# Will this change to a Trainium2 kernel pass its check?

The kernel runs 3 model parts in a row (jina, sd15, granite350) on the 8 cores of one Trainium2 chip. It is written with Tile and Bass and kept as a source tree under src/, which a build step joins into one file. The check builds it, runs it in the instruction-level simulator with the race detector on, and compares the outputs with a reference. The source before the change passes.

## The change

~~~diff
--- a/src/common/consts.py
+++ b/src/common/consts.py
@@ -29,7 +29,7 @@
             k.pool.then(nc.gpsimd.tensor_tensor(out=out, in0=out, in1=k.ident[:size, n * i : n * i + n], op=ALU.add))
     odd = k.stack4.rearrange("p (i w) -> p w i", w=2)[:, 1]
     k.consts_in = k.pool.mark(nc.gpsimd.tensor_copy(out=k.odd4, in_=odd))
-def vectors(k, names, row):
+def vectors(k, names, row, lane=None):
     ticks, first = [], row
     for name, n, width in names:
         src = k.ins[name][:]
@@ -37,7 +37,7 @@
         k.col[name] = row
         for a, b, r in ((0, full * width, full), (full * width, n, 1 if rest else 0)):
             if r:
-                ticks.append(k.stream.load(k.flat[row : row + r, : (b - a) // r], src[a:b].rearrange("(r c) -> r c", r=r), (k.flat_clear,)))
+                ticks.append(k.stream.load(k.flat[row : row + r, : (b - a) // r], src[a:b].rearrange("(r c) -> r c", r=r), (k.flat_clear,), lane))
                 row += r
     return first, row, ticks
 def turn_vectors(k, loaded):
--- a/src/common/stream.py
+++ b/src/common/stream.py
@@ -4,22 +4,23 @@
         self.k, self.n = k, 0
         self.sems = [k.tc.alloc_semaphore(f"load_{i}") for i in range(DEPTH)]
         self.count = [0] * DEPTH
-    def _turn(self, after):
+    def _turn(self, lane, after):
         i = self.n % DEPTH
         self.n += 1
-        self.k.sp.wait(*after)
+        lane.wait(*after)
         if self.count[i]:
-            self.k.sp.wait((self.sems[i], self.count[i]))
+            lane.wait((self.sems[i], self.count[i]))
         self.count[i] += 16
         return self.sems[i], self.count[i]
     def hold(self, *ticks):
         self.k.sp.wait(*ticks)
-    def load(self, out, in_, after=()):
-        sem, n = self._turn(after)
-        self.k.nc.sync.dma_start(out=out, in_=in_).then_inc(sem, 16)
+    def load(self, out, in_, after=(), lane=None):
+        lane = lane or self.k.sp
+        sem, n = self._turn(lane, after)
+        lane.eng.dma_start(out=out, in_=in_).then_inc(sem, 16)
         return sem, n
     def load_by_rank(self, out, source, after=()):
-        sem, n = self._turn(after)
+        sem, n = self._turn(self.k.sp, after)
         for arm in self.k.nc.sync.switch_core_id(n=128):
             self.k.nc.sync.dma_start(out=out, in_=source(arm.logical % 8)).then_inc(sem, 16)
         return sem, n
--- a/src/granite/ffn.py
+++ b/src/granite/ffn.py
@@ -25,10 +25,10 @@
     ticks = [k.dve.mark(nc.vector.scalar_tensor_tensor(out=g.ghn[:, lo:hi], in0=g.gx2[:, lo:hi], scalar=st.ap[:N, 15:16], in1=g.gg_m[:, lo:hi],
                                                        op0=ALU.mult, op1=ALU.mult)) for lo, hi in HALVES]
     st.free = (ticks[-1],)
-    k.pool.wait(ticks[-1])
-    g.x2_in = k.pool.mark(nc.gpsimd.tensor_scalar(out=g.gx2, in0=g.gx2, scalar1=0.25, scalar2=None, op0=ALU.mult))
     yield
     g.h2_in = turned_halves(k, g.ghn, lambda b: g.gh2T[:, 4 * b : 4 * b + 4, :], [(t,) for t in ticks], KT, N)[1]
+    k.act.wait(ticks[-1])
+    g.x2_in = k.act.mark(nc.scalar.activation(out=g.gx2, in_=g.gx2, func=ACTF.Copy, scale=0.25))
     yield
 def up(k, b):
     nc, g = k.nc, k.g
--- a/src/granite/loads.py
+++ b/src/granite/loads.py
@@ -1,12 +1,11 @@
 from src.common.base import rows
 from src.granite.config import E, G
-def caches(k, after):
+def cache(k, n, after):
     g, st = k.g, k.stream
-    g.in_ = {}
-    for n in ("k", "v"):
-        src = k.ins[f"granite350_{n}_past"][:, 0].rearrange("(i w) (p s) e -> s w p i e", s=2, w=2)
-        g.in_[n] = [st.load(getattr(g, f"g{n}c")[:, :, s, E * w : E * w + E], src[s, w], after=after) for s in range(2) for w in range(2)]
-    g.in_["cs"] = [st.load(g.gcs[:, i, :], k.ins[f"granite350_{n}"][0, :].partition_broadcast(64), after=after) for i, n in enumerate(("cos", "sin"))]
+    src = k.ins[f"granite350_{n}_past"][:, 0].rearrange("(i w) (p s) e -> s w p i e", s=2, w=2)
+    g.in_[n] = [st.load(getattr(g, f"g{n}c")[:, :, s, E * w : E * w + E], src[s, w], after=after) for s in range(2) for w in range(2)]
+def turns(k, after):
+    k.g.in_["cs"] = [k.stream.load(k.g.gcs[:, i, :], k.ins[f"granite350_{n}"][0, :].partition_broadcast(64), after=after) for i, n in enumerate(("cos", "sin"))]
 def projections(k, after):
     g, st = k.g, k.stream
     g.in_["qkv"] = [st.load(g.gwqkv[:, :, a:b], rows(k.ins[f"granite350_w_{n}"]), after=after) for n, a, b in (("q", 0, 256), ("k", 256, 320), ("v", 320, 384))]
--- a/src/granite/plan.py
+++ b/src/granite/plan.py
@@ -3,9 +3,9 @@
 from src.granite.config import D, E, FM, G, KT, N, PAIRS, S, X
 PLAN = (
     ("keep", "gx", [N, X], BF), ("keep", "grm", [128, KT, N], BF), ("keep", "grs", [N, D], BF),
-    ("gcache", "gkc", [128, PAIRS, 2, 2 * E], BF), ("gcache", "gvc", [128, PAIRS, 2, 2 * E], BF), ("gcache", "gcs", [N, 2, 32], BF),
+    ("gcache", "gkc", [128, PAIRS, 2, 2 * E], BF), ("gturn", "gvc", [128, PAIRS, 2, 2 * E], BF), ("gcache", "gcs", [N, 2, 32], BF),
     ("gcache", "grot", [N, 2, 2, 32], F32),
-    ("gturn", "gkT", [128, PAIRS, S + 2], BF),
+    ("gcache", "gkT", [128, PAIRS, S + 2], BF),
     ("gqkv", "gwqkv", [128, KT, 384], BF), ("gqkv", "gqb", [128, 2, 16, 128], BF),
     ("gact", "gxn", [N, X], BF), ("gact", "gxT", [128, 5, N], BF), ("gcache", "gt1", [N, 5, 2, 32], F32), ("gcache", "gt2", [N, 5, 2, 32], F32),
     ("gact", "gqd", [N, 5, 2, E], BF), ("gact", "gvn", [N, E], BF), ("gact", "gvx", [128, 2, 128], BF), ("gact", "gst", [128, 2, 8], F32),
@@ -17,6 +17,7 @@
 )
 def rings(k):
     g = k.g
+    g.in_ = {}
     g.st, g.p, g.act = (Ring(g, n, split(2)) for n in ("gst", "gp", "gact"))
     g.weights_in = [None] * 2
 
--- a/src/jina/loads.py
+++ b/src/jina/loads.py
@@ -17,17 +17,16 @@
     order = np.array(order, np.float32).reshape(2, 1, T)
     table = k.nc.inline_tensor(order, name="jina_order")
     query = k.nc.inline_tensor(np.ascontiguousarray(-order[:, 0, :OWN].reshape(2, 3, 128).transpose(0, 2, 1)), name="jina_query")
+    k.first_vectors = vectors(k, FIRST, 0, k.act)
     for half, out, weights in ((0, j.jx, "vk"), (1, j.jx_other, "q")):
         for a, n in ((0, 1), (1, 2)):
             j.x_in += [st.load_by_rank(out[:, a : a + n, :], x_rows(k, half, a, n))] * n
-            if half == 0:
-                take(weights[a])
+        for w in weights:
+            take(w)
         if half == 0:
-            k.first_vectors = vectors(k, FIRST, 0)
             j.posk_row = st.load_by_rank(quadrants(j.jposk), lambda me: table[me % 2, 0, :].partition_broadcast(4), (k.rows_clear,))
             j.posq_in = st.load_by_rank(j.jposq, lambda me: query[me % 2])
             j.slope_row = st.load(j.jslope[:, 0:3], ins["jina_slope"][:].partition_broadcast(128))
-    take("q")
 def small(k):
     j, st = k.j, k.stream
     for n in ("g_a", "b_a"):
--- a/src/schedule.py
+++ b/src/schedule.py
@@ -20,33 +20,31 @@
     loads.small(k)
     k.vectors = consts.vectors(k, jconfig.VECTORS + sconfig.VECTORS + gconfig.VECTORS, 64)
     loads.later(k)
-    consts.warm(k, 8)
+    consts.warm(k, 9)
 def project(k):
     j = k.j
     qkv.tile(k, 0)
-    consts.warm(k, 10)
-    for t in (1, 2):
-        qkv.tile(k, t)
-        qkv.values(k, t - 1)
+    consts.warm(k, 14)
+    qkv.tile(k, 1)
+    qkv.tile(k, 2)
+    consts.warm(k, 6)
+    qkv.values(k, 0)
     consts.turn_vectors(k, k.first_vectors)
     qkv.prepare(k)
+    qkv.values(k, 1)
     attend.positions(k)
+    qkv.values(k, 2)
     qkv.keys(k, 0)
-    gaps = [attend.gaps(k, 0)]
+    qkv.tile(k, 3)
+    gaps = [attend.gaps(k, t) for t in range(3)]
     j.made = [attend.bias(k, gaps[0], hd) for hd in range(3)]
-    for t in (3, 4, 5):
+    for t in (4, 5):
         qkv.tile(k, t)
         qkv.values(k, t - 1)
     qkv.keys(k, 1)
     qkv.queries(k, 0, 128)
     heads = iter([(t, hd) for hd in range(3) for t in (1, 2)])
     j.ahead = lambda n: j.made.extend(attend.bias(k, gaps[t], hd) for t, hd in [next(heads) for _ in range(n)])
-    def filler():
-        qkv.values(k, 5)
-        qkv.queries(k, 128, 384)
-        consts.turn_vectors(k, k.vectors)
-        gaps.extend(attend.gaps(k, t) for t in (1, 2))
-    return filler
 def last(k):
     return tuple((lane.sem, lane.n) for lane in (k.pe, k.act, k.dve, k.pool))
 def others(k):
@@ -76,19 +74,20 @@
             keys.turned(k, i, k.dve if i % 2 else k.act, after)
         k.arena.use(k, "main")
     return go
-def jina(k, filler):
+def jina(k):
     j, s, port, f = k.j, k.s, k.port, hands(k)
-    steps(attend.first_tile(k, filler), None, None, None, lambda: j.ahead(3))
+    steps(attend.first_tile(k, lambda: qkv.values(k, 5)), None, None, None, lambda: j.ahead(3), None, None, f("0:3"), None, None, f("0:3"))
+    qkv.queries(k, 128, 384)
+    consts.turn_vectors(k, k.vectors)
     k.arena.use(k, "main")
     k.stream.hold(port["jm0"].here())
     loads.last(k)
     s.w_in = {}
     sloads.take(k, ("g_a", "b_a", "wk", "wq", "wv", "wo"))
+    f("4:10")()
+    j.ga_in, j.ba_in = (consts.spread_row(k, getattr(j, f"j{n}"), j.w_in[n]) for n in ("g_a", "b_a"))
     f("4:8")()
-    j.ga_in, j.ba_in = (consts.spread_row(k, getattr(j, f"j{n}"), j.w_in[n]) for n in ("g_a", "b_a"))
-    f("4:5")()
-    steps(proj.tile(k, 0), None, None, None, f("4:3"), None, f("0:2"))
-    k.nc.scalar.preload_act_table_set(GELU)
+    steps(proj.tile(k, 0), None, None, None, lambda: (k.nc.scalar.preload_act_table_set(GELU), f("4:4")()), None, f("0:3"))
     steps(ffn.up(k, (0,)))
     k.nc.scalar.preload_act_table_set(EXP)
     f("1:0")()
@@ -96,14 +95,14 @@
     steps(ffn.down(k, 0))
     j.gm_in, j.bm_in = (consts.spread_row(k, getattr(j, f"j{n}"), j.w_in[n]) for n in ("g_m", "b_m"))
     sloads.spread(k, "g_a", "b_a")
-    f("3:6 3:5 3:6")()
-    steps(finish.tiles(k, (0,), j.jy0), f("2:4"), None, None, f("0:6"))
-    steps(first.normed(k, j.y_in), f("0:6"))
+    f("3:8 3:8 3:10")()
+    steps(finish.tiles(k, (0,), j.jy0), f("2:8"), None, None, f("0:8"))
+    steps(first.normed(k, j.y_in), f("0:10"))
     k.stream.hold(port["js0"].here())
     sloads.take(k, ("mem", "wck", "wcv"), (j.q_in, j.k_in, j.v_in))
     sloads.take(k, ("g_c", "b_c"))
     sloads.biases(k)
-    f("4:6 4:4 4:4 2:4")()
+    f("4:8 4:8 4:8 2:6")()
 def sd15(k):
     j, s, port, f = k.j, k.s, k.port, hands(k)
     turned = first.turned(k, port["sh"].here())
@@ -111,40 +110,44 @@
     k.stream.hold(port["sh"].here())
     sloads.take(k, ("wcq", "wco", "g_m", "b_m", "wgate"))
     sloads.spread(k, "g_c", "b_c")
-    f("0:4")()
+    f("0:5")()
     kT = sattend.keys(k, (*turned, s.w_in["wk"]))
     qT = sattend.queries(k, s.swq, (*turned, s.w_in["wq"]))
     v = sattend.values(k, (*turned, s.w_in["wv"]))
-    f("0:2")()
-    steps(sattend.attend(k, port["srm"], s.skT, lambda r: s.sv[:, r, :], 256, (kT, qT, v), s.smix, s.srm), f("0:14"))
+    f("0:3")()
+    steps(sattend.attend(k, port["srm"], s.skT, lambda r: s.sv[:, r, :], 256, (kT, qT, v), s.smix, s.srm), f("0:18"))
     send(k, port["y0"], ONE, finish.moves_rows(k, (0,), j.jy0), senders=8)
     sattend.memory(k)
     k.back.until(38)
     attended = last(k)
-    f("2:6 2:4")()
+    f("2:8 2:10")()
     k.stream.hold(port["srm"].here())
+    gloads.cache(k, "k", attended + tuple(port[p].gone() for p in ("jm0", "jm1", "jm2")))
     sloads.take(k, ("wup", "wdown"))
-    gloads.caches(k, attended + tuple(port[p].gone() for p in ("jm0", "jm1", "jm2")))
+    gloads.turns(k, attended)
     sloads.spread(k, "g_m", "b_m")
     steps(output.output(k, port["srm"], s.srm, s.swo, "sd15_b_o", s.sx, (s.sg_c, [s.gc_in]), (s.sb_c, [s.bc_in]), (port["sx"].here(), s.w_in["wo"], s.w_in["b_o"])),
-          f("0:8"), f("1:6 1:0"), f("0:3"))
+          f("0:10"), f("1:8 1:0"), f("0:3"))
     qT = sattend.queries(k, s.swcq, (*s.hT_in, s.w_in["wcq"]))
-    f("0:3")()
-    steps(sattend.attend(k, port["src"], s.skTm, lambda r: s.svm, 128, (qT, s.mem_in), s.smixc, s.src), f("0:8"), f("1:0"))
-    f("2:8 2:8")()
+    f("0:4")()
+    steps(sattend.attend(k, port["src"], s.skTm, lambda r: s.svm, 128, (qT, s.mem_in), s.smixc, s.src), f("0:12"), f("1:0"))
+    f("2:4")()
+    turn(k, attended, 0, 1, 2, 3)()
+    f("2:10")()
     k.stream.hold(port["src"].here())
     steps(output.output(k, port["src"], s.src, s.swco, "sd15_b_co", s.sx2, (s.sg_m, [s.gm_in]), (s.sb_m, [s.bm_in]), (s.x2_in, s.w_in["wco"], s.w_in["b_co"])),
-          f("0:8"), f("1:6 1:0"), f("0:3"))
-    turning = last(k)
-    k.nc.scalar.preload_act_table_set(GELU)
+          f("0:10"), lambda: (k.nc.scalar.preload_act_table_set(GELU), f("1:8 1:0")()), f("0:3"))
+    crossed = last(k)
     steps(sffn.up(k))
+    turn(k, attended, 4, 5)()
     sffn.down(k)
+    gloads.cache(k, "v", crossed)
     f("1:0")()
     projected = last(k)
     gloads.projections(k, projected)
     keys.clear_queries(k, projected)
     keys.rotation(k)
-    f("3:0")()
+    f("3:4")()
     k.stream.hold(port["srs"].here())
     gloads.output(k, last(k))
     odd, rows = sffn.total(k, port["srs"].here())
@@ -153,27 +156,28 @@
     keys.gain(k)
     f("4:0")()
     k.nc.scalar.preload_act_table_set(EXP)
-    turn(k, turning, 0, 1, 2, 3)()
-    j.up_over = last(k)
+    turn(k, attended, 6, 7)()
+    over = last(k)
     for n in ("gate", "up"):
-        gloads.ffn(k, n, j.up_over)
+        gloads.ffn(k, n, over)
 def granite(k):
     j, port, f = k.j, k.port, hands(k)
-    steps(gqkv.project(k, port["gx"].here()), turn(k, (), 4, 5), turn(k, (), 6, 7))
-    steps(gqkv.rotate(k), f("2:0"))
+    steps(gqkv.project(k, port["gx"].here()), f("0:8"), f("0:4"))
+    steps(gqkv.rotate(k), f("0:6"), f("0:2"))
     gqkv.new_values(k)
     got = [gattend.scores(k, t) for t in range(2)]
-    steps(gattend.weights(k, 0, *got[0]), f("2:0"))
-    steps(gattend.weights(k, 1, *got[1]), f("2:0"))
+    steps(gattend.weights(k, 0, *got[0]))
+    steps(gattend.weights(k, 1, *got[1]), f("0:4"))
     gattend.mixing(k)
-    gloads.ffn(k, "down", last(k) + tuple(port[p].gone() for p in ("js1", "js2")))
-    f("5:8")()
-    steps(gffn.output(k, port["grm"].here(), (j.y_in,)), f("0:8"), f("0:6"), f("0:4"))
-def end(k):
-    port, f = k.port, hands(k)
+    f("6:4")()
+    over = last(k)
+    gloads.ffn(k, "down", over + tuple(port[p].gone() for p in ("js1", "js2")))
+    steps(gffn.output(k, port["grm"].here(), over), f("0:10"), f("0:8"), f("0:4"))
     hidden = [gffn.up(k, b) for b in range(2)]
     send(k, port["grs"], HALF, gffn.moves(k), (gffn.down(k, hidden),))
-    f("0:20")()
+    f("5:10")()
+def end(k):
+    port = k.port
     send(k, port["y2"], ONE, gffn.moves_rows(k), gffn.total(k, port["grs"].here()), senders=8)
     exchange.settle(k)
 def run(tc, ins, outs):
@@ -195,7 +199,8 @@
         k.back = Background(k, others(k))
         with section(k, "jina"):
             start(k)
-            jina(k, project(k))
+            project(k)
+            jina(k)
         with section(k, "sd15"):
             sd15(k)
         with section(k, "granite"):
~~~

## Review

The diff moves gvc from group gcache to gturn and gkT from gturn to gcache in src/granite/plan.py. Where are these groups, the semaphore waits for them and the arena uses set in src/, and which code names gvc, gkT and in_?

~~~text
$ grep -rnE 'gcache|gturn|gvc|gkT|arena|up_over|g\.in_' src
src/schedule.py:3:from src.common.arena import Arena
src/schedule.py:74:        k.arena.use(k, "back")
src/schedule.py:77:        k.arena.use(k, "main")
src/schedule.py:82:    k.arena.use(k, "main")
src/schedule.py:157:    j.up_over = last(k)
src/schedule.py:159:        gloads.ffn(k, n, j.up_over)
src/schedule.py:182:        k.arena = Arena(k, stack)
src/schedule.py:184:            k.arena.fill(space, plan)
src/schedule.py:185:        k.arena.banks(k)
src/schedule.py:191:            k.arena.rows(k, i, out.shape)
src/common/section.py:12:    k.arena.named()
src/common/section.py:17:        done[fin, len(k.lanes)] = k.arena.named()
src/common/arena.py:12:    "gcache": (28928, 43200), "gqkv": (72128, 16896), "gffn": (89024, 54336),
src/common/arena.py:14:    "gturn": (164096, 16512), "gact": (180608, 11200), "gout": (191808, 19200),
src/common/arena.py:21:        stack.enter_context(k.nc.sbuf_tensor("arena", [128, SIZE // 4], F32))
src/common/background.py:6:            self.k.arena.use(self.k, "back")
src/common/background.py:9:            self.k.arena.use(self.k, "main")
src/build.py:3:The modules import each other as usual, by full path: "from src.common.arena import place", "from src.common import arena".
src/granite/plan.py:6:    ("gcache", "gkc", [128, PAIRS, 2, 2 * E], BF), ("gcache", "gvc", [128, PAIRS, 2, 2 * E], BF), ("gcache", "gcs", [N, 2, 32], BF),
src/granite/plan.py:7:    ("gcache", "grot", [N, 2, 2, 32], F32),
src/granite/plan.py:8:    ("gturn", "gkT", [128, PAIRS, S + 2], BF),
src/granite/plan.py:10:    ("gact", "gxn", [N, X], BF), ("gact", "gxT", [128, 5, N], BF), ("gcache", "gt1", [N, 5, 2, 32], F32), ("gcache", "gt2", [N, 5, 2, 32], F32),
src/granite/ffn.py:11:    k.pe.wait(arrived, g.in_["o"])
src/granite/ffn.py:24:    k.dve.wait(root, g.in_["g_m"])
src/granite/ffn.py:36:    k.pe.wait(g.in_["gate"], g.in_["up"], *g.h2_in)
src/granite/ffn.py:52:    k.pe.wait(g.in_["down"], *hidden)
src/granite/loads.py:5:    g.in_ = {}
src/granite/loads.py:8:        g.in_[n] = [st.load(getattr(g, f"g{n}c")[:, :, s, E * w : E * w + E], src[s, w], after=after) for s in range(2) for w in range(2)]
src/granite/loads.py:9:    g.in_["cs"] = [st.load(g.gcs[:, i, :], k.ins[f"granite350_{n}"][0, :].partition_broadcast(64), after=after) for i, n in enumerate(("cos", "sin"))]
src/granite/loads.py:12:    g.in_["qkv"] = [st.load(g.gwqkv[:, :, a:b], rows(k.ins[f"granite350_w_{n}"]), after=after) for n, a, b in (("q", 0, 256), ("k", 256, 320), ("v", 320, 384))]
src/granite/loads.py:15:    g.in_["o"] = st.load(g.gwo, rows(k.ins["granite350_w_o"]), after=after)
src/granite/loads.py:16:    g.in_["g_m"] = st.load(g.gg_m, k.ins["granite350_g_m"][:].partition_broadcast(64), after=after)
src/granite/loads.py:18:    k.g.in_[name] = k.stream.load(getattr(k.g, f"gw{name}"), rows(k.ins[f"granite350_w_{name}"]), after=after)
src/granite/attend.py:10:        inst = nc.tensor.matmul(mm.ap[:, : S + 1], lhsT=g.gqb[:, t, i, :], rhs=g.gkT[:, 16 * t + i, : S + 1], start=i == 0, stop=i == 15)
src/granite/attend.py:37:    k.pe.wait(*g.in_["v"], g.vx_in)
src/granite/attend.py:44:                nc.tensor.matmul(out, lhsT=g.gvc[:, 16 * t + i, s, :], rhs=g.gpT[:, t, s, c : c + 8], start=s == 0, stop=False)
src/granite/qkv.py:67:        g.new_in.append(copy(k, lane, g.gkT[lo : lo + E, :, S : S + 1], key))
src/granite/keys.py:7:    k.pe.wait(*g.in_["k"], k.ident_in)
src/granite/keys.py:12:    g.keys_in = copy(k, lane, g.gkT[:, 4 * i : 4 * i + 4, 0:S], tr.bf.rearrange("p (a s) -> p a s", a=4))
src/granite/keys.py:19:    k.dve.wait(k.cols_in, *g.in_["qkv"])
(41 lines in all)
~~~

The list shows the ranges in src/common/arena.py: gcache at 28928 with size 43200, gturn at 164096 with size 16512, gact at 180608. The diff changes which group holds gvc and gkT. What else lies at these bytes, and does the arena check the group sizes?

~~~text
$ cat -n src/common/arena.py | sed -n '1,75p'
1	from contextlib import ExitStack
2	from concourse import mybir
3	from src.common.base import BF, F32, Space
4	from src.common.order import Ring
5	ZONES = {
6	    "keep": (0, 28928),
7	    "att": (28928, 43200),
8	    "pro": (72128, 16896),
9	    "ffn": (89024, 54336),
10	    "short": (143360, 20736),
11	    "sd": (164096, 47104),
12	    "gcache": (28928, 43200), "gqkv": (72128, 16896), "gffn": (89024, 54336),
13	    "sact": (143360, 13824), "sfirst": (157184, 6912), "slate": (157184, 6912),
14	    "gturn": (164096, 16512), "gact": (180608, 11200), "gout": (191808, 19200),
15	}
16	SIZE = 212736
17	class Arena:
18	    def __init__(self, k, stack: ExitStack):
19	        self.nc, self.tensors, self.dram = k.nc, [], []
20	        self.base = -(-k.nc.sbuf_base // 32) * 32
21	        stack.enter_context(k.nc.sbuf_tensor("arena", [128, SIZE // 4], F32))
22	        self.used = {z: 0 for z in ZONES}
23	        self.psum = stack.enter_context(k.nc.psum_tensor("banks", [128, 8, 512], F32))
24	        k.tensors["psum"] = self.psum
25	    def place(self, space, zone, name, shape, dtype):
26	        first, size = ZONES[zone]
27	        at = self.used[zone]
28	        n = mybir.dt.size(dtype)
29	        for d in shape[1:]:
30	            n *= d
31	        self.used[zone] = at + -(-n // 32) * 32
32	        assert self.used[zone] <= size, f"zone {zone} is full at {name}: {self.used[zone]}"
33	        t = self.nc.alloc_sbuf_tensor_at(name, list(shape), dtype, offset=self.base + first + at)
34	        self.tensors.append(t)
35	        space.tensors[name] = t
36	    def fill(self, space, plan):
37	        for zone, name, shape, dtype in plan:
38	            self.place(space, zone, name, shape, dtype)
39	    def named(self):
40	        names, Space.named = Space.named, set()
41	        return [t[:] for t in [*self.tensors, self.psum, *self.dram] if t.name in names]
42	    def rows(self, k, i, shape):
43	        t = self.nc.dram_tensor(f"rows_{i}", list(shape), BF)
44	        self.dram.append(t)
45	        k.tensors[f"y{i}"] = t
46	    def banks(self, k):
47	        one = Ring(k, "psum", lambda p: [p[:, i, :] for i in range(4)])
48	        two = Ring(k, "psum", lambda p: [p[:, 4:6, :], p[:, 6:8, :]])
49	        low, high = one.part(0, 1), one.part(2, 3)
50	        self.sets = {"all": (low, high, two), "main": (high, high, two.part(0)), "back": (low, low, two.part(1))}
51	        self.use(k, "all")
52	    def use(self, k, name):
53	        k.tr, k.mm, k.acc = self.sets[name]
~~~

The list gave the two plan lines that the diff moves but no sizes of PAIRS, S and E. What are the shapes and groups of all the granite tiles around them?

~~~text
$ cat -n src/granite/plan.py | sed -n '1,40p'
1	from src.common.base import BF, F32
2	from src.common.order import Ring, split
3	from src.granite.config import D, E, FM, G, KT, N, PAIRS, S, X
4	PLAN = (
5	    ("keep", "gx", [N, X], BF), ("keep", "grm", [128, KT, N], BF), ("keep", "grs", [N, D], BF),
6	    ("gcache", "gkc", [128, PAIRS, 2, 2 * E], BF), ("gcache", "gvc", [128, PAIRS, 2, 2 * E], BF), ("gcache", "gcs", [N, 2, 32], BF),
7	    ("gcache", "grot", [N, 2, 2, 32], F32),
8	    ("gturn", "gkT", [128, PAIRS, S + 2], BF),
9	    ("gqkv", "gwqkv", [128, KT, 384], BF), ("gqkv", "gqb", [128, 2, 16, 128], BF),
10	    ("gact", "gxn", [N, X], BF), ("gact", "gxT", [128, 5, N], BF), ("gcache", "gt1", [N, 5, 2, 32], F32), ("gcache", "gt2", [N, 5, 2, 32], F32),
11	    ("gact", "gqd", [N, 5, 2, E], BF), ("gact", "gvn", [N, E], BF), ("gact", "gvx", [128, 2, 128], BF), ("gact", "gst", [128, 2, 8], F32),
12	    ("gact", "gp", [128, 2, S + 2], BF), ("gact", "gpT", [128, 2, 2, 128], BF), ("gact", "gdn", [128, 2, 128], BF), ("gact", "gmix", [128, 2, N], BF),
13	    ("gout", "gwo", [128, KT, D], BF), ("gout", "gg_m", [N, D], BF), ("gffn", "gwgate", [128, KT, 128 * FM], BF), ("gffn", "gwup", [128, KT, 128 * FM], BF),
14	    ("gffn", "ghn", [N, D], BF), ("gffn", "gwdown", [128, FM, D], BF), ("gffn", "gx2", [N, D], F32),
15	    ("gffn", "gh2T", [128, KT, N], BF), ("gffn", "gpart", [N, D], BF),
16	    ("gact", "gact", [128, 2, 128], F32), ("gact", "ghid", [128, FM, N], BF), ("gffn", "gy", [16, D], BF),
17	)
18	def rings(k):
19	    g = k.g
20	    g.st, g.p, g.act = (Ring(g, n, split(2)) for n in ("gst", "gp", "gact"))
21	    g.weights_in = [None] * 2
~~~

Placement is a bump within zones, with gcache over att at 28928 and gturn over sd at 164096, so gvc now lies over sd tiles and gkT over att tiles. In which order does the old schedule issue the loads and turns up to line 92?

~~~text
$ cat -n src/schedule.py | sed -n '14,92p'
14	def start(k):
15	    j, s = k.j, k.s
16	    k.nc.scalar.preload_act_table_set(EXP)
17	    consts.build(k)
18	    consts.clear_rows(k, j.jposk, j.jg_a, j.jb_a, j.jg_m, j.jb_m, s.sg_a, s.sb_a, s.sg_c, s.sb_c, s.sg_m, s.sb_m)
19	    loads.early(k)
20	    loads.small(k)
21	    k.vectors = consts.vectors(k, jconfig.VECTORS + sconfig.VECTORS + gconfig.VECTORS, 64)
22	    loads.later(k)
23	    consts.warm(k, 8)
24	def project(k):
25	    j = k.j
26	    qkv.tile(k, 0)
27	    consts.warm(k, 10)
28	    for t in (1, 2):
29	        qkv.tile(k, t)
30	        qkv.values(k, t - 1)
31	    consts.turn_vectors(k, k.first_vectors)
32	    qkv.prepare(k)
33	    attend.positions(k)
34	    qkv.keys(k, 0)
35	    gaps = [attend.gaps(k, 0)]
36	    j.made = [attend.bias(k, gaps[0], hd) for hd in range(3)]
37	    for t in (3, 4, 5):
38	        qkv.tile(k, t)
39	        qkv.values(k, t - 1)
40	    qkv.keys(k, 1)
41	    qkv.queries(k, 0, 128)
42	    heads = iter([(t, hd) for hd in range(3) for t in (1, 2)])
43	    j.ahead = lambda n: j.made.extend(attend.bias(k, gaps[t], hd) for t, hd in [next(heads) for _ in range(n)])
44	    def filler():
45	        qkv.values(k, 5)
46	        qkv.queries(k, 128, 384)
47	        consts.turn_vectors(k, k.vectors)
48	        gaps.extend(attend.gaps(k, t) for t in (1, 2))
49	    return filler
50	def last(k):
51	    return tuple((lane.sem, lane.n) for lane in (k.pe, k.act, k.dve, k.pool))
52	def others(k):
53	    j = k.j
54	    yield from weave(2, *(attend.tile(k, t, lambda: j.made.pop(0)) for t in (1, 2)))
55	    yield from proj.tile_apart(k, 1)
56	    yield from proj.tile_apart(k, 2)
57	    yield from ffn.up(k, (1, 2))
58	    yield from ffn.down(k, 1)
59	    yield from ffn.down(k, 2)
60	    yield from finish.tiles(k, (1, 2), j.jy12)
61	    send(k, k.port["y0"], ONE, finish.moves_rows(k, (1, 2), j.jy12), (j.y_in,), senders=8)
62	    yield
63	def hands(k):
64	    def f(plan):
65	        def go():
66	            for n, m in (p.split(":") for p in plan.split()):
67	                k.back.fill(int(n))
68	                if int(m):
69	                    consts.warm(k, int(m))
70	        return go
71	    return f
72	def turn(k, after, *which):
73	    def go():
74	        k.arena.use(k, "back")
75	        for i in which:
76	            keys.turned(k, i, k.dve if i % 2 else k.act, after)
77	        k.arena.use(k, "main")
78	    return go
79	def jina(k, filler):
80	    j, s, port, f = k.j, k.s, k.port, hands(k)
81	    steps(attend.first_tile(k, filler), None, None, None, lambda: j.ahead(3))
82	    k.arena.use(k, "main")
83	    k.stream.hold(port["jm0"].here())
84	    loads.last(k)
85	    s.w_in = {}
86	    sloads.take(k, ("g_a", "b_a", "wk", "wq", "wv", "wo"))
87	    f("4:8")()
88	    j.ga_in, j.ba_in = (consts.spread_row(k, getattr(j, f"j{n}"), j.w_in[n]) for n in ("g_a", "b_a"))
89	    f("4:5")()
90	    steps(proj.tile(k, 0), None, None, None, f("4:3"), None, f("0:2"))
91	    k.nc.scalar.preload_act_table_set(GELU)
92	    steps(ffn.up(k, (0,)))
~~~

gcache shares bytes with att and gturn with sd, per ZONES lines 7 to 14. Which tiles of the plans in src/ are placed in att, sd, short, pro, sact, sfirst, slate and ffn, and with what shapes?

~~~text
$ grep -rnE '\("(att|sd|short|pro|sact|sfirst|slate|ffn)", |^[A-Z, ]+ = [0-9(]' src
src/common/arena.py:16:SIZE = 212736
src/common/stream.py:1:DEPTH = 24
src/common/consts.py:4:PLAN = (
src/jina/proj.py:6:HALVES = ((0, 384), (384, 768))
src/jina/config.py:1:T, D, F = 768, 768, 3072
src/jina/config.py:2:EPS = 1e-5
src/jina/config.py:3:SCALE = 0.125
src/jina/config.py:4:HEADS, E = 3, 64
src/jina/plan.py:4:PLAN = (
src/jina/plan.py:6:    ("short", "jx_other", [128, 3, D], BF), ("short", "jxT", [128, KT, T], BF),
src/jina/plan.py:7:    ("short", "jwq", [128, KT, 192], BF), ("short", "jwk", [128, KT, 192], BF), ("short", "jwv", [128, KT, 192], BF),
src/jina/plan.py:8:    ("att", "jkT", [128, 2, T], BF), ("att", "jqT", [128, 2, OWN], BF), ("att", "jv", [128, 6, 192], BF),
src/jina/plan.py:9:    ("att", "jposk", [128, T], F32), ("att", "jposq", [128, 3], F32), ("att", "jslope", [128, 4], BF), ("att", "jslopef", [128, 4], F32),
src/jina/plan.py:10:    ("att", "jgap", [128, 3, T], F32), ("att", "jbias", [128, 3, T], F32), ("att", "js", [128, 2, T], F32),
src/jina/plan.py:11:    ("att", "jp", [128, 2, T], BF), ("att", "jpT", [128, 2, 6, 128], BF), ("att", "jst", [128, 4, 4], F32),
src/jina/plan.py:12:    ("att", "jmix", [128, 2, 192], BF), ("att", "jmab", [128, 3, 128], BF), ("att", "jmc", [64, 3, 128], BF),
src/jina/plan.py:13:    ("pro", "jx", [128, 3, D], BF), ("pro", "jwo", [128, 6, D], BF), ("pro", "jg_a", [128, D], BF), ("pro", "jb_a", [128, D], BF),
src/jina/plan.py:14:    ("ffn", "jwgate", [128, KT, 128 * FM], BF), ("ffn", "jwup", [128, KT, 128 * FM], BF), ("ffn", "jwdown", [128, FM, D], BF),
src/jina/plan.py:15:    ("ffn", "jg_m", [64, D], BF), ("ffn", "jb_m", [64, D], BF),
src/jina/plan.py:16:    ("ffn", "jx1", [128, 3, D], BF), ("ffn", "jx1T", [128, KT, OWN], BF),
src/jina/plan.py:17:    ("ffn", "jhid", [128, FM, OWN], BF), ("ffn", "jg", [128, 2, 256], F32),
src/jina/plan.py:18:    ("ffn", "jpart", [128, 3, D], BF), ("ffn", "jy0", [32, D], BF), ("ffn", "jy12", [64, D], BF),
src/jina/qkv.py:5:MS = ((0, 0, 128), (1, 128, 64))
src/sd15/config.py:1:T, D, F, R, C = 256, 640, 2560, 128, 768
src/sd15/config.py:2:EPS = 1e-5
src/sd15/config.py:3:SCALE = 0.111803399
src/sd15/config.py:4:HEADS, E = 2, 80
src/sd15/config.py:7:HALVES = ((0, 320), (320, 640))
src/sd15/plan.py:5:PLAN = (
src/sd15/plan.py:8:    ("sd", "swq", [128, KT, W], BF), ("sd", "swk", [128, KT, W], BF), ("sd", "swv", [128, KT, W], BF), ("sd", "swo", [128, KT, D], BF),
src/sd15/plan.py:9:    ("sd", "swcq", [128, KT, W], BF), ("sd", "swco", [128, KT, D], BF),
src/sd15/plan.py:10:    ("sd", "sg_a", [32, D], BF), ("sd", "sb_a", [32, D], BF), ("sd", "sg_c", [128, D], BF), ("sd", "sb_c", [128, D], BF),
src/sd15/plan.py:11:    ("sd", "sg_m", [128, D], BF), ("sd", "sb_m", [128, D], BF), ("sd", "skTm", [E, HEADS, R], BF), ("sd", "svm", [128, W], BF),
src/sd15/plan.py:12:    ("sd", "swgate", [128, KT, 128 * FM], BF), ("sd", "swup", [128, KT, 128 * FM], BF), ("sd", "swdown", [128, FM, D], BF),
src/sd15/plan.py:13:    ("sact", "sh0", [32, D], BF), ("sact", "sx2", [128, D], BF), ("sact", "shn", [128, D], BF), ("sact", "shT", [128, KT, T], BF),
src/sd15/plan.py:14:    ("sact", "sqT", [E, HEADS, 128], BF), ("sact", "skT", [E, HEADS, T], BF), ("sact", "sv", [128, 2, W], BF), ("sact", "sst", [128, 8], F32),
src/sd15/plan.py:15:    ("sact", "sp", [128, HEADS, T], BF), ("sact", "spT", [128, HEADS * 2, 128], BF), ("sact", "smix", [E, HEADS, 128], BF), ("sact", "smixc", [E, HEADS, 128], BF),
src/sd15/plan.py:16:    ("sfirst", "smem", [128, C], BF), ("sfirst", "swck", [128, 6, W], BF), ("sfirst", "swcv", [128, 6, W], BF), ("sfirst", "smT", [128, 6, R], BF),
src/sd15/plan.py:17:    ("slate", "shid", [128, FM, 128], BF), ("slate", "sg", [128, 2, 128], F32), ("slate", "spart", [128, D], BF),
src/sd15/plan.py:18:    ("slate", "sy", [32, D], BF), ("slate", "sodd", [16, D], BF),
(51 lines in all)
~~~

The new schedule leaves five background steps, f("5:10"), until after gffn.output, gffn.up and gffn.down, and it passes last(k) in place of j.y_in. Plans show jg_m and jb_m in ffn, and gx2 in gffn, at the same base 89024. Which FM, KT, OWN, D and N fix the offsets?

~~~text
$ grep -rnE '(KT|FM|OWN|PAIRS|, S|^S|^N|W|^X|^D|Q)\b.* = |^(D|N|E|G|S|X)\b' src
src/jina/config.py:5:KT = D // 128
src/jina/config.py:6:OWN = T // 2
src/jina/config.py:7:FM = F // 4 // 128
src/jina/config.py:8:_Q = ("core_a", "core_b")
src/sd15/config.py:5:KT = D // 128
src/sd15/config.py:6:FM = F // 4 // 128
src/sd15/config.py:8:_Q = ("core_a", "core_b")
src/sd15/plan.py:4:W = HEADS * E
src/granite/config.py:1:B, D, G, E, S, F = 128, 1024, 4, 64, 256, 2048
src/granite/config.py:5:KT = D // 128
src/granite/config.py:6:N = B // 2
src/granite/config.py:7:PAIRS = N // 2
src/granite/config.py:8:FM = F // 4 // 128
src/granite/config.py:9:X = 640
src/granite/config.py:10:_Q = ("core_a", "core_b")
~~~

others() in src/schedule.py ends with ffn.down of tiles 1 and 2, finish.tiles on jy12 and a send. Which waits guard the writes of ghn, gx2, gh2T, gpart and gy in the granite feed-forward code that the diff edits?

~~~text
$ cat -n src/granite/ffn.py | sed -n '1,75p'
1	from src.common.base import ACTF, ALU
2	from src.common.blocks import copy, product, turned_halves
3	from src.granite.config import D, FM, KT, N, RES, X
4	from src.granite.qkv import inverse_rms
5	HALVES = ((0, 512), (512, 1024))
6	PARTS = ((0, 512, 0), (512, X, 512), (X, D, 0))
7	def output(k, arrived, after):
8	    nc, g = k.nc, k.g
9	    k.dve.wait(*after)
10	    acc = k.acc.take(k.pe)
11	    k.pe.wait(arrived, g.in_["o"])
12	    done = [k.pe.mark(product(k, acc.ap[:N, b, :], [(g.grm[:, c, :], g.gwo[:, c, lo:hi]) for c in range(KT)])) for b, (lo, hi) in enumerate(HALVES)]
13	    yield
14	    for lo, hi, at in PARTS:
15	        b = lo // 512
16	        k.dve.wait(done[b])
17	        inst = nc.vector.scalar_tensor_tensor(out=g.gx2[:, lo:hi], in0=acc.ap[:N, b, lo - 512 * b : hi - 512 * b], scalar=RES,
18	                                              in1=g.gx[:, at : at + hi - lo], op0=ALU.mult, op1=ALU.add)
19	    tick = k.dve.then(inst)
20	    acc.free = (tick,)
21	    st = k.ln_ring.take(k.dve, k.act)
22	    root = inverse_rms(k, st.ap, [(g.gx2[:, lo:hi], g.ghn[:, lo:hi]) for lo, hi in HALVES], tick)
23	    yield
24	    k.dve.wait(root, g.in_["g_m"])
25	    ticks = [k.dve.mark(nc.vector.scalar_tensor_tensor(out=g.ghn[:, lo:hi], in0=g.gx2[:, lo:hi], scalar=st.ap[:N, 15:16], in1=g.gg_m[:, lo:hi],
26	                                                       op0=ALU.mult, op1=ALU.mult)) for lo, hi in HALVES]
27	    st.free = (ticks[-1],)
28	    k.pool.wait(ticks[-1])
29	    g.x2_in = k.pool.mark(nc.gpsimd.tensor_scalar(out=g.gx2, in0=g.gx2, scalar1=0.25, scalar2=None, op0=ALU.mult))
30	    yield
31	    g.h2_in = turned_halves(k, g.ghn, lambda b: g.gh2T[:, 4 * b : 4 * b + 4, :], [(t,) for t in ticks], KT, N)[1]
32	    yield
33	def up(k, b):
34	    nc, g = k.nc, k.g
35	    mm = k.mm.take(k.pe)
36	    k.pe.wait(g.in_["gate"], g.in_["up"], *g.h2_in)
37	    for c, w in ((0, g.gwgate), (1, g.gwup)):
38	        for m in range(2):
39	            at = 128 * (2 * b + m)
40	            inst = product(k, mm.ap[:, 128 * c + N * m : 128 * c + N * m + N], [(w[:, i, at : at + 128], g.gh2T[:, i, :]) for i in range(KT)])
41	    a = g.act.take(k.act)
42	    k.act.wait(k.pe.mark(inst))
43	    tick = k.act.mark(nc.scalar.activation(out=a.ap, in_=mm.ap[:, 0:128], func=ACTF.Silu))
44	    k.dve.wait(tick)
45	    tick = k.dve.mark(nc.vector.tensor_tensor(out=g.ghid[:, 2 * b : 2 * b + 2, :], in0=mm.ap[:, 128:256].rearrange("p (m t) -> p m t", m=2),
46	                                              in1=a.ap.rearrange("p (m t) -> p m t", m=2), op=ALU.mult))
47	    mm.free = a.free = (tick,)
48	    return tick
49	def down(k, hidden):
50	    nc, g = k.nc, k.g
51	    acc = k.acc.take(k.pe)
52	    k.pe.wait(g.in_["down"], *hidden)
53	    done = [k.pe.mark(product(k, acc.ap[:N, b, :], [(g.ghid[:, m, :], g.gwdown[:, m, lo:hi]) for m in range(FM)])) for b, (lo, hi) in enumerate(HALVES)]
54	    k.dve.wait(g.x2_in)
55	    for b, (lo, hi) in enumerate(HALVES):
56	        k.dve.wait(done[b])
57	        inst = nc.vector.scalar_tensor_tensor(out=g.gpart[:, lo:hi], in0=acc.ap[:N, b, :], scalar=RES, in1=g.gx2[:, lo:hi], op0=ALU.mult, op1=ALU.add)
58	    tick = k.dve.mark(inst)
59	    acc.free = (tick,)
60	    return tick
61	def moves(k):
62	    def of(me):
63	        lo = 16 * (me // 2)
64	        return [(to, k.g.gpart[16 * (to // 2) : 16 * (to // 2) + 16, :], k.g.grs[lo : lo + 16, :], 4) for to in range(me % 2, 8, 2)]
65	    return of
66	def total(k, arrived):
67	    g, ticks = k.g, []
68	    acc = k.acc.take(k.pe)
69	    k.pe.wait(arrived)
70	    for b, ((lo, hi), lane) in enumerate(zip(HALVES, (k.act, k.dve))):
71	        lane.wait(k.pe.mark(product(k, acc.ap[:16, b, :], [(k.stack16, g.grs[:, lo:hi])])))
72	        ticks.append(copy(k, lane, g.gy[:, lo:hi], acc.ap[:16, b, :]))
73	    acc.free = tuple(ticks)
74	    return ticks
75	def moves_rows(k):
~~~

The hazard is that the tail of others() reads jina ffn tiles after granite overwrites them. Which lines of src/jina/finish.py read jg_m, jb_m, jx1, jpart and jy12, and where do they yield?

~~~text
$ grep -rnE 'yield|^def |def |jg_m|jb_m|jx1\b|jpart|jy12|y_in|while|range\(|next|getattr\(j|jwdown' src/jina/finish.py
5:def tiles(k, ts, out):
15:    yield
21:    yield
23:    yield
25:    ready = norm.gained(k, out, parts, st.ap, root, j.jg_m, j.jb_m, n)
27:    j.y_in = ready[-1]
28:    yield
29:def moves_rows(k, ts, out):
30:    def of(me):
~~~

Order of the background steps decides the same hazard. How does Background count the steps in fill and until?

~~~text
$ cat -n src/common/background.py | sed -n '1,40p'
1	class Background:
2	    def __init__(self, k, steps):
3	        self.k, self.steps, self.count = k, steps, 0
4	    def fill(self, n=1):
5	        if n:
6	            self.k.arena.use(self.k, "back")
7	            for _ in range(n):
8	                self.count += next(self.steps, self) is not self
9	            self.k.arena.use(self.k, "main")
10	    def until(self, count):
11	        self.fill(max(0, count - self.count))
12	def weave(lag, *stages):
13	    waiting = [(i * lag, s) for i, s in enumerate(stages)]
14	    while waiting:
15	        for i, (behind, s) in enumerate(list(waiting)):
16	            if behind:
17	                waiting[i] = behind - 1, s
18	            elif next(s, waiting) is waiting:
19	                waiting[i] = None
20	            else:
21	                yield
22	        waiting = [w for w in waiting if w]
23	def steps(stage, *between):
24	    for i, _ in enumerate(stage):
25	        if i < len(between) and between[i]:
26	            between[i]()
~~~

Granite FM is 4 and jina FM is 6, and Background counts each yield of others(). Old and new schedules both issue 65 steps before the down load: the fills before until(38) already make 38, so until adds none, and 27 follow. How many yields has each stage of others()?

~~~text
$ grep -rnE '^def |yield|^ +for .*:$|^ +if .*:$|^[A-Z]+ = |weave' src/jina
src/jina/proj.py:6:HALVES = ((0, 384), (384, 768))
src/jina/proj.py:7:def product_and_moments(k, t, out):
src/jina/proj.py:12:    for b, (lo, hi) in enumerate(HALVES):
src/jina/proj.py:15:    for b, (lo, hi) in enumerate(HALVES):
src/jina/proj.py:17:        yield
src/jina/proj.py:20:    for b in (0, 1):
src/jina/proj.py:23:    yield
src/jina/proj.py:25:    yield
src/jina/proj.py:27:def tile(k, t):
src/jina/proj.py:29:    yield from product_and_moments(k, t, got)
src/jina/proj.py:34:    yield
src/jina/proj.py:36:    yield
src/jina/proj.py:37:def tile_apart(k, t):
src/jina/proj.py:39:    yield from product_and_moments(k, t, got)
src/jina/proj.py:44:    for v, _, lo, hi in parts:
src/jina/proj.py:47:    yield
src/jina/proj.py:51:    yield
src/jina/proj.py:53:    yield
src/jina/config.py:2:EPS = 1e-5
src/jina/config.py:3:SCALE = 0.125
src/jina/config.py:5:KT = D // 128
src/jina/config.py:6:OWN = T // 2
src/jina/config.py:7:FM = F // 4 // 128
src/jina/config.py:9:SPEC = {
src/jina/config.py:14:FIRST = [("jina_b_k", 192, 128), ("jina_b_q", 192, 128), ("jina_b_v", 192, 128)]
src/jina/config.py:15:VECTORS = [("jina_b_gate", 768, 128), ("jina_b_up", 768, 128)]
src/jina/config.py:16:def first(h, t):
src/jina/plan.py:4:PLAN = (
src/jina/plan.py:20:def rings(k):
src/jina/finish.py:5:def tiles(k, ts, out):
src/jina/finish.py:11:    for b, (lo, hi) in enumerate(HALVES):
src/jina/finish.py:12:        for i, t in enumerate(ts):
src/jina/finish.py:15:    yield
src/jina/finish.py:18:    for b in (0, 1):
src/jina/finish.py:21:    yield
src/jina/finish.py:23:    yield
src/jina/finish.py:28:    yield
src/jina/finish.py:29:def moves_rows(k, ts, out):
src/jina/ffn.py:7:def up(k, ts):
src/jina/ffn.py:20:        for t in ts:
(98 lines in all)
~~~

The src/jina/finish.py grep showed four yields and a read of j.jg_m and j.jb_m at line 25, whose result becomes j.y_in. Granite output writes gx2 at line 17 of its file. What waits and reads surround line 25?

~~~text
$ cat -n src/jina/finish.py | sed -n '1,36p'
1	from src.common import norm
2	from src.common.blocks import product
3	from src.jina.config import EPS, first
4	from src.jina.proj import HALVES
5	def tiles(k, ts, out):
6	    j = k.j
7	    n = 32 * len(ts)
8	    acc = k.acc.take(k.pe)
9	    k.pe.wait(k.consts_in, *(k.port[f"js{t}"].here() for t in ts))
10	    done = []
11	    for b, (lo, hi) in enumerate(HALVES):
12	        for i, t in enumerate(ts):
13	            mm = product(k, acc.ap[32 * i : 32 * i + 32, b, :384], [(k.stack4, j.jrs[:, t, lo:hi])])
14	        done.append(k.pe.mark(mm))
15	    yield
16	    st = k.ln_ring.take(k.dve, k.act)
17	    parts = [(acc.ap[:n, b, :384],) * 2 + HALVES[b] for b in (0, 1)]
18	    for b in (0, 1):
19	        tick = norm.stats(k, st.ap, b, parts[b][0], done[b])
20	    tick = norm.moments(k, st.ap, tick, 2, n)
21	    yield
22	    root = norm.inverse_root(k, st.ap, tick, n, EPS)
23	    yield
24	    k.dve.wait(j.gm_in, j.bm_in)
25	    ready = norm.gained(k, out, parts, st.ap, root, j.jg_m, j.jb_m, n)
26	    acc.free = st.free = (ready[-1],)
27	    j.y_in = ready[-1]
28	    yield
29	def moves_rows(k, ts, out):
30	    def of(me):
31	        q, h = me // 2, me % 2
32	        return [(0, out[32 * i : 32 * i + 32, :], k.y0[first(h, t) + 32 * q : first(h, t) + 32 * q + 32, :], 8 // len(ts)) for i, t in enumerate(ts)]
33	    return of
~~~

The finish stage is the tail of others(). What fills does the old schedule issue around the lines that the diff hides, from line 92 on, so that the step count at the granite loads is exact?

~~~text
$ cat -n src/schedule.py | sed -n '92,171p'
92	    steps(ffn.up(k, (0,)))
93	    k.nc.scalar.preload_act_table_set(EXP)
94	    f("1:0")()
95	    j.ahead(3)
96	    steps(ffn.down(k, 0))
97	    j.gm_in, j.bm_in = (consts.spread_row(k, getattr(j, f"j{n}"), j.w_in[n]) for n in ("g_m", "b_m"))
98	    sloads.spread(k, "g_a", "b_a")
99	    f("3:6 3:5 3:6")()
100	    steps(finish.tiles(k, (0,), j.jy0), f("2:4"), None, None, f("0:6"))
101	    steps(first.normed(k, j.y_in), f("0:6"))
102	    k.stream.hold(port["js0"].here())
103	    sloads.take(k, ("mem", "wck", "wcv"), (j.q_in, j.k_in, j.v_in))
104	    sloads.take(k, ("g_c", "b_c"))
105	    sloads.biases(k)
106	    f("4:6 4:4 4:4 2:4")()
107	def sd15(k):
108	    j, s, port, f = k.j, k.s, k.port, hands(k)
109	    turned = first.turned(k, port["sh"].here())
110	    send(k, port["sx"], HALF, first.moves_rows(k), (port["sh"].here(),))
111	    k.stream.hold(port["sh"].here())
112	    sloads.take(k, ("wcq", "wco", "g_m", "b_m", "wgate"))
113	    sloads.spread(k, "g_c", "b_c")
114	    f("0:4")()
115	    kT = sattend.keys(k, (*turned, s.w_in["wk"]))
116	    qT = sattend.queries(k, s.swq, (*turned, s.w_in["wq"]))
117	    v = sattend.values(k, (*turned, s.w_in["wv"]))
118	    f("0:2")()
119	    steps(sattend.attend(k, port["srm"], s.skT, lambda r: s.sv[:, r, :], 256, (kT, qT, v), s.smix, s.srm), f("0:14"))
120	    send(k, port["y0"], ONE, finish.moves_rows(k, (0,), j.jy0), senders=8)
121	    sattend.memory(k)
122	    k.back.until(38)
123	    attended = last(k)
124	    f("2:6 2:4")()
125	    k.stream.hold(port["srm"].here())
126	    sloads.take(k, ("wup", "wdown"))
127	    gloads.caches(k, attended + tuple(port[p].gone() for p in ("jm0", "jm1", "jm2")))
128	    sloads.spread(k, "g_m", "b_m")
129	    steps(output.output(k, port["srm"], s.srm, s.swo, "sd15_b_o", s.sx, (s.sg_c, [s.gc_in]), (s.sb_c, [s.bc_in]), (port["sx"].here(), s.w_in["wo"], s.w_in["b_o"])),
130	          f("0:8"), f("1:6 1:0"), f("0:3"))
131	    qT = sattend.queries(k, s.swcq, (*s.hT_in, s.w_in["wcq"]))
132	    f("0:3")()
133	    steps(sattend.attend(k, port["src"], s.skTm, lambda r: s.svm, 128, (qT, s.mem_in), s.smixc, s.src), f("0:8"), f("1:0"))
134	    f("2:8 2:8")()
135	    k.stream.hold(port["src"].here())
136	    steps(output.output(k, port["src"], s.src, s.swco, "sd15_b_co", s.sx2, (s.sg_m, [s.gm_in]), (s.sb_m, [s.bm_in]), (s.x2_in, s.w_in["wco"], s.w_in["b_co"])),
137	          f("0:8"), f("1:6 1:0"), f("0:3"))
138	    turning = last(k)
139	    k.nc.scalar.preload_act_table_set(GELU)
140	    steps(sffn.up(k))
141	    sffn.down(k)
142	    f("1:0")()
143	    projected = last(k)
144	    gloads.projections(k, projected)
145	    keys.clear_queries(k, projected)
146	    keys.rotation(k)
147	    f("3:0")()
148	    k.stream.hold(port["srs"].here())
149	    gloads.output(k, last(k))
150	    odd, rows = sffn.total(k, port["srs"].here())
151	    send(k, port["gx"], HALF, sffn.moves_odd(k), odd)
152	    send(k, port["y1"], ONE, sffn.moves_rows(k), rows, senders=8)
153	    keys.gain(k)
154	    f("4:0")()
155	    k.nc.scalar.preload_act_table_set(EXP)
156	    turn(k, turning, 0, 1, 2, 3)()
157	    j.up_over = last(k)
158	    for n in ("gate", "up"):
159	        gloads.ffn(k, n, j.up_over)
160	def granite(k):
161	    j, port, f = k.j, k.port, hands(k)
162	    steps(gqkv.project(k, port["gx"].here()), turn(k, (), 4, 5), turn(k, (), 6, 7))
163	    steps(gqkv.rotate(k), f("2:0"))
164	    gqkv.new_values(k)
165	    got = [gattend.scores(k, t) for t in range(2)]
166	    steps(gattend.weights(k, 0, *got[0]), f("2:0"))
167	    steps(gattend.weights(k, 1, *got[1]), f("2:0"))
168	    gattend.mixing(k)
169	    gloads.ffn(k, "down", last(k) + tuple(port[p].gone() for p in ("js1", "js2")))
170	    f("5:8")()
171	    steps(gffn.output(k, port["grm"].here(), (j.y_in,)), f("0:8"), f("0:6"), f("0:4"))
~~~

The lines showed four yields in finish.tiles, with the read of jg_m and jb_m before the fourth, and old fills that reach 65 steps before the down load and 70 before gffn.output. The cut listing did not show every yield of others(), so its length stays likely 70. What does the check report for finish.tiles in the changed kernel?

## Verdict

1. The change swaps gkT and gvc between gcache and gturn, moves loads and warm-ups, and moves five background steps, f("5:8") before and f("5:10") now, from before gffn.output to after gffn.down.
2. Before, schedule.py:170 issued the last five steps, then gffn.output made DVE wait for j.y_in, set at finish.py:27. Now output waits for last(k), taken at step 65, before those five.
3. Fills up to until(38) give 38 steps; then 4+2+1+4+2+1+3+4 make 59, and 6 in granite make 65. others() ends with finish.tiles (four yields) and one send yield, so steps 66 to 70 are likely these. The yields of the earlier stages were not all printed.
4. Bytes from base 89024: with KT 8, FM 4, D 1024, gwgate 8192 + gwup 8192 + ghn 2048 + gwdown 8192 put gx2 at 26624 to 30720. With KT 6, FM 6, D 768, three jina weights of 9216 put jg_m at 27648 to 29184 and jb_m up to 30720. Both lie inside gx2, on the same 64 partitions.
5. gffn.output writes gx2 (ffn.py:17) and scales it; then finish.py:25 reads jg_m and jb_m. This weighs most: the gain and bias read are granite's bytes.
6. Left open: gvc over sd tiles (crossed precedes sffn.up), gkT over att tiles (attended precedes), and the first vectors loaded from the activation queue. No lines close them; each is likely sound.
7. Outcome: a read of memory that now belongs to another tensor.

Forecast: bad read.

## The check

~~~text
tile_stack_jina_sd15_granite350.py: 35 modules, 1612 lines
E   concourse.bass_interp.WorkerFailure: Worker process crashed during simulation: 2 (exit code 1), 3 (exit code 1), 6 (exit code 1), 7 (exit code 1), 8 (exit code 1)
E   Worker 2 raised RuntimeError: Attempt to read data for sbuf tensor timed_kernel/jg_m_138 (id: 51) accessed memory that's potentially conflicting with
E     - timed_kernel/gx2_218 (debug: Some(OpDebugInfo(OpDebugInfoData { op_name: None, tensorizer_id: None, filename: Some("tile_stack_jina_sd15_granite350.py"), lineno: Some(102), bass_funcname: Some("common_arena__Arena.place"), kernel_name: Some("test_tile_stack_jina_sd15_granite350:timed_kernel"), 
E    [len(self.mem_ids) = 136]
E   caused by RuntimeError: in instruction I-8395: OpDebugInfo(OpDebugInfoData { op_name: None, tensorizer_id: None, filename: Some("tile_stack_jina_sd15_granite350.py"), lineno: Some(804), bass_funcname: Some("common_norm__gained"), kernel_name: Some("test_tile_stack_jina_sd15_granite350:timed_kernel"), 
E   (The other workers' errors are in this exception's `raised`, and on stderr.)
1 failed
~~~

## Finding the cause

The check answered that common_norm__gained read jg_m after gx2 had been written over its bytes. The cure could be to place jg_m and jb_m above the 35840 bytes that gffn uses. Which exact lines of src/jina/plan.py place them, and what follows them in the ffn zone?

~~~text
$ cat -n src/jina/plan.py | sed -n '1,24p'
1	from src.common.base import BF, F32
2	from src.common.order import Ring, split
3	from src.jina.config import D, FM, KT, OWN, T
4	PLAN = (
5	    ("keep", "jrm", [128, 3, 6, 128], BF), ("keep", "jrs", [128, 3, D], BF),
6	    ("short", "jx_other", [128, 3, D], BF), ("short", "jxT", [128, KT, T], BF),
7	    ("short", "jwq", [128, KT, 192], BF), ("short", "jwk", [128, KT, 192], BF), ("short", "jwv", [128, KT, 192], BF),
8	    ("att", "jkT", [128, 2, T], BF), ("att", "jqT", [128, 2, OWN], BF), ("att", "jv", [128, 6, 192], BF),
9	    ("att", "jposk", [128, T], F32), ("att", "jposq", [128, 3], F32), ("att", "jslope", [128, 4], BF), ("att", "jslopef", [128, 4], F32),
10	    ("att", "jgap", [128, 3, T], F32), ("att", "jbias", [128, 3, T], F32), ("att", "js", [128, 2, T], F32),
11	    ("att", "jp", [128, 2, T], BF), ("att", "jpT", [128, 2, 6, 128], BF), ("att", "jst", [128, 4, 4], F32),
12	    ("att", "jmix", [128, 2, 192], BF), ("att", "jmab", [128, 3, 128], BF), ("att", "jmc", [64, 3, 128], BF),
13	    ("pro", "jx", [128, 3, D], BF), ("pro", "jwo", [128, 6, D], BF), ("pro", "jg_a", [128, D], BF), ("pro", "jb_a", [128, D], BF),
14	    ("ffn", "jwgate", [128, KT, 128 * FM], BF), ("ffn", "jwup", [128, KT, 128 * FM], BF), ("ffn", "jwdown", [128, FM, D], BF),
15	    ("ffn", "jg_m", [64, D], BF), ("ffn", "jb_m", [64, D], BF),
16	    ("ffn", "jx1", [128, 3, D], BF), ("ffn", "jx1T", [128, KT, OWN], BF),
17	    ("ffn", "jhid", [128, FM, OWN], BF), ("ffn", "jg", [128, 2, 256], F32),
18	    ("ffn", "jpart", [128, 3, D], BF), ("ffn", "jy0", [32, D], BF), ("ffn", "jy12", [64, D], BF),
19	)
20	def rings(k):
21	    j = k.j
22	    j.bias, j.s, j.p, j.pT = (Ring(j, n, split(c)) for n, c in (("jbias", 3), ("js", 2), ("jp", 2), ("jpT", 2)))
23	    j.st, j.gact = Ring(j, "jst", split(4)), Ring(j, "jg", split(2))
24	    j.mix, j.gap = Ring(j, "jmix", split(2)), Ring(j, "jgap", split(3))
~~~

A new placement would put gx2, gh2T, gpart and gy over jx1 and jx1T. Which lines of src/ read or write jx1, jx1T, jhid, jpart, jg_m, jb_m and the jy tiles, so that the accesses left after step 65 are known?

~~~text
$ grep -rnE 'jx1|jhid|jpart|jg_m|jb_m|jy0|jy12|j\.jg\b|"jg"|f"j\{n\}"' src
src/schedule.py:18:    consts.clear_rows(k, j.jposk, j.jg_a, j.jb_a, j.jg_m, j.jb_m, s.sg_a, s.sb_a, s.sg_c, s.sb_c, s.sg_m, s.sb_m)
src/schedule.py:58:    yield from finish.tiles(k, (1, 2), j.jy12)
src/schedule.py:59:    send(k, k.port["y0"], ONE, finish.moves_rows(k, (1, 2), j.jy12), (j.y_in,), senders=8)
src/schedule.py:88:    j.ga_in, j.ba_in = (consts.spread_row(k, getattr(j, f"j{n}"), j.w_in[n]) for n in ("g_a", "b_a"))
src/schedule.py:96:    j.gm_in, j.bm_in = (consts.spread_row(k, getattr(j, f"j{n}"), j.w_in[n]) for n in ("g_m", "b_m"))
src/schedule.py:99:    steps(finish.tiles(k, (0,), j.jy0), f("2:8"), None, None, f("0:8"))
src/schedule.py:119:    send(k, port["y0"], ONE, finish.moves_rows(k, (0,), j.jy0), senders=8)
src/jina/proj.py:32:    ready = norm.gained(k, j.jx1[:, t, :], parts, st.ap, root, j.jg_a, j.jb_a, 128)
src/jina/proj.py:35:    j.x1T_in[t] = turned_halves(k, j.jx1[:, t, :], lambda b: j.jx1T[:, 3 * b : 3 * b + 3, 128 * t : 128 * t + 128], [(r,) for r in ready])[1]
src/jina/proj.py:41:    out = j.jx1[:, t, :]
src/jina/proj.py:52:    j.x1T_in[t] = turned_halves(k, out, lambda b: j.jx1T[:, 3 * b : 3 * b + 3, 128 * t : 128 * t + 128], ((tick,), (tick,)), lanes=(k.act, k.act))[1]
src/jina/plan.py:15:    ("ffn", "jg_m", [64, D], BF), ("ffn", "jb_m", [64, D], BF),
src/jina/plan.py:16:    ("ffn", "jx1", [128, 3, D], BF), ("ffn", "jx1T", [128, KT, OWN], BF),
src/jina/plan.py:17:    ("ffn", "jhid", [128, FM, OWN], BF), ("ffn", "jg", [128, 2, 256], F32),
src/jina/plan.py:18:    ("ffn", "jpart", [128, 3, D], BF), ("ffn", "jy0", [32, D], BF), ("ffn", "jy12", [64, D], BF),
src/jina/plan.py:23:    j.st, j.gact = Ring(j, "jst", split(4)), Ring(j, "jg", split(2))
src/jina/finish.py:25:    ready = norm.gained(k, out, parts, st.ap, root, j.jg_m, j.jb_m, n)
src/jina/ffn.py:17:        tick = k.dve.mark(nc.vector.scalar_tensor_tensor(out=j.jhid[:, m, lo:hi], in0=mm.ap[:, 256 : 256 + n], scalar=column(k, "jina_b_up", m),
src/jina/ffn.py:26:            inst = product(k, mm.ap[:, 256 * c : 256 * c + n], [(w[:, i, 128 * m : 128 * m + 128], j.jx1T[:, i, lo:hi]) for i in range(KT)])
src/jina/ffn.py:39:        product(k, acc.ap[:, b, :384], [bias_pair(k, "jina_b_down", lo, hi, True), (k.quarter, j.jx1[:, t, lo:hi])], closes=False)
src/jina/ffn.py:43:        pairs = [(j.jhid[:, m, 128 * t : 128 * t + 128], j.jwdown[:, m, lo:hi]) for m in range(FM)]
src/jina/ffn.py:49:        ticks.append(copy(k, lane, j.jpart[:, t, lo:hi], acc.ap[:, b, :384]))
src/jina/ffn.py:56:        return [(to, k.j.jpart[32 * (to // 2) : 32 * (to // 2) + 32, t, :], k.j.jrs[lo : lo + 32, t, :], 4) for to in range(me % 2, 8, 2)]
src/jina/loads.py:33:        j.w_in[n] = load_row(k, getattr(j, f"j{n}"), f"jina_{n}")
src/jina/loads.py:48:        j.w_in[n] = load_row(k, getattr(j, f"j{n}"), f"jina_{n}")
src/sd15/first.py:6:    s, y = k.s, k.j.jy0
src/sd15/first.py:28:        return [(to, k.j.jy0[:, 0:640], k.s.sx[lo : lo + 32, :], 4) for to in range(me % 2, 8, 2)]
~~~

The stage before finish.tiles in others() is ffn.down. Where do up and down of src/jina/ffn.py yield, and which of their accesses to jx1, jx1T and jpart come before their last yield?

~~~text
$ cat -n src/jina/ffn.py | sed -n '1,60p'
1	from src.common.base import ACTF, ALU
2	from src.common.blocks import copy, product
3	from src.common.consts import bias_pair, column
4	from src.common.exchange import HALF, send
5	from src.jina.config import FM, KT
6	from src.jina.proj import HALVES
7	def up(k, ts):
8	    nc, j = k.nc, k.j
9	    lo, hi = 128 * ts[0], 128 * ts[-1] + 128
10	    n = hi - lo
11	    k.pe.wait(j.w_in["gate"], j.w_in["up"], *(tick for t in ts for tick in j.x1T_in[t]))
12	    def gate(m, mm, done):
13	        g = j.gact.take(k.act)
14	        k.act.wait(done)
15	        tick = k.act.mark(nc.scalar.activation(out=g.ap[:, :n], in_=mm.ap[:, :n], func=ACTF.Gelu_apprx_tanh, bias=column(k, "jina_b_gate", m)))
16	        k.dve.wait(tick)
17	        tick = k.dve.mark(nc.vector.scalar_tensor_tensor(out=j.jhid[:, m, lo:hi], in0=mm.ap[:, 256 : 256 + n], scalar=column(k, "jina_b_up", m),
18	                                                         in1=g.ap[:, :n], op0=ALU.add, op1=ALU.mult))
19	        mm.free = g.free = (tick,)
20	        for t in ts:
21	            j.hid_in[t] = tick
22	    behind = None
23	    for m in range(FM):
24	        mm = k.mm.take(k.pe)
25	        for c, w in ((0, j.jwgate), (1, j.jwup)):
26	            inst = product(k, mm.ap[:, 256 * c : 256 * c + n], [(w[:, i, 128 * m : 128 * m + 128], j.jx1T[:, i, lo:hi]) for i in range(KT)])
27	        done = k.pe.mark(inst)
28	        if behind:
29	            gate(*behind)
30	        behind = m, mm, done
31	        yield
32	    gate(*behind)
33	    yield
34	def down(k, t):
35	    j = k.j
36	    acc = k.acc.take(k.pe)
37	    k.pe.wait(j.w_in["down"], j.w_in["b_down"])
38	    for b, (lo, hi) in enumerate(HALVES):
39	        product(k, acc.ap[:, b, :384], [bias_pair(k, "jina_b_down", lo, hi, True), (k.quarter, j.jx1[:, t, lo:hi])], closes=False)
40	    k.pe.wait(j.hid_in[t])
41	    done, ticks = [], []
42	    for b, (lo, hi) in enumerate(HALVES):
43	        pairs = [(j.jhid[:, m, 128 * t : 128 * t + 128], j.jwdown[:, m, lo:hi]) for m in range(FM)]
44	        done.append(k.pe.mark(product(k, acc.ap[:, b, :384], pairs, opens=False)))
45	        yield
46	    for b, (lo, hi) in enumerate(HALVES):
47	        lane = (k.act, k.dve)[b]
48	        lane.wait(done[b])
49	        ticks.append(copy(k, lane, j.jpart[:, t, lo:hi], acc.ap[:, b, :384]))
50	    acc.free = tuple(ticks)
51	    send(k, k.port[f"js{t}"], HALF, moves(k, t), ticks)
52	    yield
53	def moves(k, t):
54	    def of(me):
55	        lo = 32 * (me // 2)
56	        return [(to, k.j.jpart[32 * (to // 2) : 32 * (to // 2) + 32, t, :], k.j.jrs[lo : lo + 32, t, :], 4) for to in range(me % 2, 8, 2)]
57	    return of
~~~

The change also moved the granite steps. Which calls stand around the down load and gffn.output in the changed source, and does last(k) there precede the writes of gx2?

~~~text
$ cat -n src/schedule.py | sed -n '136,184p'
136	    f("2:10")()
137	    k.stream.hold(port["src"].here())
138	    steps(output.output(k, port["src"], s.src, s.swco, "sd15_b_co", s.sx2, (s.sg_m, [s.gm_in]), (s.sb_m, [s.bm_in]), (s.x2_in, s.w_in["wco"], s.w_in["b_co"])),
139	          f("0:10"), lambda: (k.nc.scalar.preload_act_table_set(GELU), f("1:8 1:0")()), f("0:3"))
140	    crossed = last(k)
141	    steps(sffn.up(k))
142	    turn(k, attended, 4, 5)()
143	    sffn.down(k)
144	    gloads.cache(k, "v", crossed)
145	    f("1:0")()
146	    projected = last(k)
147	    gloads.projections(k, projected)
148	    keys.clear_queries(k, projected)
149	    keys.rotation(k)
150	    f("3:4")()
151	    k.stream.hold(port["srs"].here())
152	    gloads.output(k, last(k))
153	    odd, rows = sffn.total(k, port["srs"].here())
154	    send(k, port["gx"], HALF, sffn.moves_odd(k), odd)
155	    send(k, port["y1"], ONE, sffn.moves_rows(k), rows, senders=8)
156	    keys.gain(k)
157	    f("4:0")()
158	    k.nc.scalar.preload_act_table_set(EXP)
159	    turn(k, attended, 6, 7)()
160	    over = last(k)
161	    for n in ("gate", "up"):
162	        gloads.ffn(k, n, over)
163	def granite(k):
164	    j, port, f = k.j, k.port, hands(k)
165	    steps(gqkv.project(k, port["gx"].here()), f("0:8"), f("0:4"))
166	    steps(gqkv.rotate(k), f("0:6"), f("0:2"))
167	    gqkv.new_values(k)
168	    got = [gattend.scores(k, t) for t in range(2)]
169	    steps(gattend.weights(k, 0, *got[0]))
170	    steps(gattend.weights(k, 1, *got[1]), f("0:4"))
171	    gattend.mixing(k)
172	    f("6:4")()
173	    over = last(k)
174	    gloads.ffn(k, "down", over + tuple(port[p].gone() for p in ("js1", "js2")))
175	    steps(gffn.output(k, port["grm"].here(), over), f("0:10"), f("0:8"), f("0:4"))
176	    hidden = [gffn.up(k, b) for b in range(2)]
177	    send(k, port["grs"], HALF, gffn.moves(k), (gffn.down(k, hidden),))
178	    f("5:10")()
179	def end(k):
180	    port = k.port
181	    send(k, port["y2"], ONE, gffn.moves_rows(k), gffn.total(k, port["grs"].here()), senders=8)
182	    exchange.settle(k)
183	def run(tc, ins, outs):
184	    k = Kit(tc, ins, outs)
~~~

The changed source takes last(k) at line 173, before gffn.output at line 175 and f("5:10") at line 178. In the greps of src/, jx1 and jx1T are last used in ffn.down and ffn.up, issued by step 65, while jg_m and jb_m are read in finish.tiles. Does the check pass with these two tiles placed above jpart?

The message names a read of jg_m in norm.gained that finds bytes last written through gx2. By base 89024, jg_m and jb_m lie at 27648 to 30720, gx2 at 26624 to 30720. others() has 38 steps to the until mark, then 14 in proj.tile_apart, 7 in ffn.up and 6 in ffn.down, which makes 65, the count issued at schedule.py:172. finish.tiles(1, 2) is in the five steps after it. The change moved these from before gffn.output to line 178, so ffn.py:17 writes gx2 before finish.py:25 reads jg_m and jb_m. Placed after jpart, the two start at 48128, above the 35840 bytes of gffn. Granite's tiles then cover jx1 and jx1T, whose last accesses stand in steps up to 65 and are covered by last(k).

~~~diff
--- a/src/jina/plan.py
+++ b/src/jina/plan.py
@@ -12,10 +12,10 @@
     ("att", "jmix", [128, 2, 192], BF), ("att", "jmab", [128, 3, 128], BF), ("att", "jmc", [64, 3, 128], BF),
     ("pro", "jx", [128, 3, D], BF), ("pro", "jwo", [128, 6, D], BF), ("pro", "jg_a", [128, D], BF), ("pro", "jb_a", [128, D], BF),
     ("ffn", "jwgate", [128, KT, 128 * FM], BF), ("ffn", "jwup", [128, KT, 128 * FM], BF), ("ffn", "jwdown", [128, FM, D], BF),
-    ("ffn", "jg_m", [64, D], BF), ("ffn", "jb_m", [64, D], BF),
     ("ffn", "jx1", [128, 3, D], BF), ("ffn", "jx1T", [128, KT, OWN], BF),
     ("ffn", "jhid", [128, FM, OWN], BF), ("ffn", "jg", [128, 2, 256], F32),
-    ("ffn", "jpart", [128, 3, D], BF), ("ffn", "jy0", [32, D], BF), ("ffn", "jy12", [64, D], BF),
+    ("ffn", "jpart", [128, 3, D], BF), ("ffn", "jg_m", [64, D], BF), ("ffn", "jb_m", [64, D], BF),
+    ("ffn", "jy0", [32, D], BF), ("ffn", "jy12", [64, D], BF),
 )
 def rings(k):
     j = k.j
~~~

The build should still fit the ffn zone, since the sum of sizes is unchanged, and the conflict between jg_m and gx2 should disappear. The check likely passes; the hazards left open for gvc, gkT and the first vectors could still show, with a low likelihood.

~~~text
tile_stack_jina_sd15_granite350.py: 35 modules, 1612 lines
Relative error of output 0 in the simulator: 4.811e-03
Relative error of output 1 in the simulator: 7.692e-03
Relative error of output 2 in the simulator: 8.052e-03
1 passed
~~~

The fix was run again with one part left out at a time (lines of the changed kernel):
- src/jina/plan.py:15: needed; without it: E   AssertionError: zone ffn is full at jy0: 55808
- src/jina/plan.py:18: needed; without it: E   AttributeError: jg_m

## Why

In the changed src/schedule.py the last five background steps, which hold finish.tiles for tiles 1 and 2, stand after gffn.output, and output waits for last(k) instead of j.y_in. From base 89024, gx2 fills bytes 26624 to 30720, and jg_m and jb_m fill 27648 to 30720. So src/granite/ffn.py:17 writes gx2 before norm.gained, called at src/jina/finish.py:25, reads jg_m; the check named this read and gx2. With only jg_m and jb_m moved behind jpart in src/jina/plan.py, the check passed, which bears this out. In these runs, gx2 and the two jina tiles on shared bytes held while finish.tiles was issued before gffn.output, failed when it was issued after, and the later place held once the bytes were apart.

Read before the verdict: src/common/arena.py:1-75, src/granite/plan.py:1-40, src/schedule.py:14-92, src/granite/ffn.py:1-75, src/common/background.py:1-40, src/jina/finish.py:1-36, src/schedule.py:92-171.
